# Will this change to a Trainium2 kernel pass its check?

The kernel runs 3 model parts in a row (f5, fnetb, gmlpl) on the 8 cores of one Trainium2 chip. It is written with Tile and Bass and kept as a source tree under src/, which a build step joins into one file. The check builds it, runs it in the instruction-level simulator with the race detector on, and compares the outputs with a reference. The source before the change passes.

## The change

~~~diff
--- a/src/f5/config.py
+++ b/src/f5/config.py
@@ -5,6 +5,6 @@
 EPS = 1e-6
 SCALE = 0.125
 PER_CORE = D // CORES
-WARM_FIRST, WARM_TURN, WARM_MIX, WARM_NORM, WARM_TOKENS = 16, 24, 8, 9, 10
-WARM_STEP = 5
+WARM_FIRST, WARM_TURN, WARM_MIX, WARM_NORM, WARM_TOKENS = 16, 24, 8, 8, 10
+WARM_STEP = 3
 
--- a/src/f5/front.py
+++ b/src/f5/front.py
@@ -27,9 +27,9 @@
     first.scale_by_act(2)
     first.scale(1)
     first.scale(3)
-    modulate.add_one(nc, s, early)
     first.finish(4)
     spread = rope.spread(nc, s, b)
+    modulate.add_one(nc, s, early)
     first.scale(5)
     first.scale(4)
     s.wait(nc.tensor, early.ready)
--- a/src/f5/rope.py
+++ b/src/f5/rope.py
@@ -13,7 +13,7 @@
     marks = []
     for t, two in enumerate((b.cos2, b.sin2)):
         src = b.cs[:, t, :, :].unsqueeze(3).unsqueeze(2).broadcast_to([128, KT, 2, 32, 2])
-        marks.append(s.up("pool", nc.gpsimd.tensor_copy(two[:, :, :].rearrange("p a (h i u) -> p a h i u", h=2, u=2), src)))
+        marks.append(s.up("act", nc.scalar.copy(two[:, :, :].rearrange("p a (h i u) -> p a h i u", h=2, u=2), src)))
     return marks
 def turn(nc, arena, s, b, consts, marks):
     for t, two in enumerate((b.cos2, b.sin2)):
@@ -22,8 +22,8 @@
             out = spare(arena, 2 + 3 * t + a // 2)[:, (a % 2) * 128 : (a % 2) * 128 + 128]
             last = nc.tensor.transpose(out, two[:, 2 * (2 - a // 2) + a % 2, :], consts.eye)
     s.up("pe", last)
-    s.keep(b.cs[:, :, :, :], by="pool")
-    s.keep(b.cos2[:, :, :], b.sin2[:, :, :], by="pe pool")
+    s.keep(b.cs[:, :, :, :], by="act")
+    s.keep(b.cos2[:, :, :], b.sin2[:, :, :], by="pe act")
 def take(nc, arena, s, b, bank, free=None):
     t, j = (bank - 2) // 3, (bank - 2) % 3
     dst = (b.cosT, b.sinT)[t][:, :].rearrange("p (c b i) -> p b c i", b=BLOCKS, i=BLOCK)[:, j]
--- a/src/fnetb/stages.py
+++ b/src/fnetb/stages.py
@@ -36,7 +36,7 @@
         if i == 0:
             stream.together(vectors.load(f, ins, 1))
             stream.hold()
-            stream.load(weights[0][6:] + up[:2] + down[:1])
+            stream.load(weights[0][6:] + up[:2])
             stream.hold(2)
             stream.load(up[2:])
             fed(k, i)
@@ -58,9 +58,9 @@
                 vectors.spread(nc, arena, s, f, consts)
             keep_warm(nc, arena, sections, consts, 6, WARM_SPREAD)
             stream.hold()
-            stream.load(down[1:2])
+            stream.load(down[:1])
             stream.hold(2)
-            stream.load(down[2:])
+            stream.load(down[1:])
             value_weights(stream, g, ins, me)
             small_loads(stream, g, own, ins, me)
             stream.hold(3)
~~~

## Review

The diff moves modulate.add_one after rope.spread in src/f5/front.py and moves the spread copies from gpsimd to scalar. This read asks what src/f5/front.py places around that hunk and what the code there waits on.

~~~text
$ cat -n src/f5/front.py | sed -n '1,75p'
1	from src.common.warm import warm
2	from src.f5 import modulate, rope
3	from src.f5.config import WARM_FIRST, WARM_TURN
4	from src.f5.ln1 import FirstNorm
5	SPARE = 384
6	def near(nc, arena, s, b, consts):
7	    consts.fill(nc, s)
8	    out = arena.bank(0, modulate.NEAR, at=SPARE)
9	    s.wait(nc.tensor, modulate.silu_cond(nc, s, b, consts, arena.bank16(1, 1, at=2 * SPARE)))
10	    mark = modulate.product(nc, s, b, b.w_near, modulate.NEAR, out)
11	    modulate.rows(nc, s, consts, b.near_part, arena.bank(1, 128, rows=modulate.NEAR, at=SPARE), b.near_rows, modulate.copy(nc, s, out, b.near_part, mark))
12	    s.keep(b.w_near[:, :], b.silu16[:, :], b.cond[:, :], by="pe act")
13	    s.keep(b.half[:, :], b.silu[:, :], b.near_rows[:, :], by="act")
14	    s.keep(b.near_part[:, :], *arena.banks(0), by="pe act")
15	def run(nc, arena, s, b, consts, early):
16	    turned = early.transpose(nc, s, arena.bank16(0, early.n, at=2 * SPARE + 32), consts)
17	    first = FirstNorm(nc, arena, s, b, consts)
18	    first.stats(0)
19	    first.stats_by_act(1)
20	    early.copy(nc, s, turned)
21	    first.stats(2)
22	    first.scale_by_act(0)
23	    first.stats(3)
24	    first.finish(1)
25	    first.stats_by_act(4)
26	    first.stats(5)
27	    first.scale_by_act(2)
28	    first.scale(1)
29	    first.scale(3)
30	    modulate.add_one(nc, s, early)
31	    first.finish(4)
32	    spread = rope.spread(nc, s, b)
33	    first.scale(5)
34	    first.scale(4)
35	    s.wait(nc.tensor, early.ready)
36	    warm(nc, arena, consts, 0, WARM_FIRST, cols=128, at=SPARE)
37	    for a, n in ((0, WARM_TURN), (1, 2), (3, 2), (5, 2), (2, 0)):
38	        first.turn(a)
39	        if n:
40	            warm(nc, arena, consts, 0, n, cols=128, at=SPARE)
41	    mod = modulate.total(nc, s, b, consts, arena.bank(1, modulate.NEAR, at=SPARE), b.near, 0, early.col("b_mod", 0, modulate.NEAR))
42	    last = first.turn(4, {1: mod})
43	    s.at(last, *arena.banks(0))
44	    rope.turn(nc, arena, s, b, consts, spread)
45	    first.keep()
46	    s.at(mod, b.mod[:, :])
47	    s.keep(b.near[:, :, :], consts.raw[:, :], consts.all[:, :], *arena.banks(*range(2, 8)), by="pe")
48	    s.keep(early.rows[:, :], early.cols[:, :], by="pe act dve pool")
~~~

Those lines show add_one at line 30 before finish(4), rope.spread at line 32, and a tensor wait on early.ready at line 35; they do not show semaphore counts. Which engine does modulate.add_one, named in the diff, run on, and what does it signal and wait for?

~~~text
$ cat -n src/f5/modulate.py | sed -n '1,70p'
1	from concourse import mybir
2	from src.f5.config import KD
3	ALU, ACTF = mybir.AluOpType, mybir.ActivationFunctionType
4	NEAR, FAR = 2 * KD, 4 * KD
5	ROWS = 16
6	def silu_cond(nc, s, b, consts, out):
7	    s.wait(nc.tensor, consts.filled)
8	    s.wait(nc.scalar, s.up("pe", nc.tensor.transpose(out, b.cond[:, :], consts.ones[0:1, 0:1])))
9	    s.up("act", nc.scalar.activation(b.silu[:, :], out, ACTF.Tanh, scale=0.5))
10	    s.wait(nc.scalar, s.up("act", nc.scalar.activation(b.half[:, :], out, ACTF.Identity, scale=0.5)))
11	    return s.up("act", nc.scalar.activation(b.silu16[:, :], b.silu[:, :], ACTF.Identity, bias=b.half[:, :], scale=b.half[:, :]))
12	def product(nc, s, b, w, n, out):
13	    for j in range(n):
14	        last = nc.tensor.matmul(out[:, j : j + 1], w[:, j * 128 : (j + 1) * 128], b.silu16[:, :], start=True, stop=True)
15	    return s.up("pe", last)
16	def copy(nc, s, out, part, mark):
17	    s.wait(nc.scalar, mark)
18	    return s.up("act", nc.scalar.copy(part[:, :], out))
19	def rows(nc, s, consts, part, turned, dst, copied):
20	    s.wait(nc.tensor, copied)
21	    s.wait(nc.scalar, s.up("pe", nc.tensor.transpose(turned, part[:, :], consts.eye32)))
22	    return s.up("act", nc.scalar.copy(dst[:, :], turned))
23	def add_one(nc, s, early):
24	    s.wait(nc.gpsimd, early.ready)
25	    for m in (1, 4):
26	        col = early.col("b_mod", 8 * m, KD)
27	        last = nc.gpsimd.tensor_scalar_add(col, col, 1.0)
28	    s.up("pool", last)
29	def total(nc, s, b, consts, out, every, first, bias):
30	    n = every.shape[1]
31	    for u in range(n):
32	        last = nc.tensor.matmul(out[:, ROWS * u : ROWS * (u + 1)], every[:, u, :], consts.stack32, start=True, stop=True)
33	    s.wait(nc.vector, s.up("pe", last))
34	    return s.up("dve", nc.vector.tensor_tensor(b.mod[:, first : first + ROWS * n], out, bias, ALU.add))
35	def turn(nc, s, b, consts, out, mark):
36	    s.wait(nc.tensor, mark)
37	    s.wait(nc.scalar, s.up("pe", nc.tensor.transpose(out, b.mod[:, :], consts.eye32)))
38	    s.keep(b.mod[:, :], consts.raw[:, :], by="pe dve")
39	    return s.up("act", nc.scalar.copy(b.modT[:, :], out), b.modT[:, :])
40	def gates(nc, arena, s, b, consts):
41	    for i, m in enumerate((2, 5)):
42	        for h in range(2):
43	            out = arena.bank(2 * i + h, 512, rows=b.gates.shape[0])
44	            for c in range(4):
45	                one = consts.eye32[0:48, 8 * m + 4 * h + c : 8 * m + 4 * h + c + 1].broadcast_to([48, b.gates.shape[0]])
46	                last = nc.tensor.matmul(out[:, c * 128 : (c + 1) * 128], one, b.modT[:, :], start=True, stop=True)
47	            engine, line, move = ((nc.scalar, "act", nc.scalar.copy), (nc.vector, "dve", nc.vector.tensor_copy))[h]
48	            s.wait(engine, s.up("pe", last))
49	            s.up(line, move(b.gates[:, i, h * 512 : (h + 1) * 512], out))
50	    s.keep(b.modT[:, :], consts.raw[:, :], by="pe")
51	    s.keep(b.gates[:, :, :], *arena.banks(*range(4)), by="pe act dve")
~~~

add_one runs on gpsimd and signals pool at modulate.py line 28, returning no mark; total's vector add at line 34 reads the b_mod columns that front.py line 41 passes it, after a wait on pe at line 33. Do FirstNorm methods, imported from src/f5/ln1.py at front.py line 4, put a pool increment behind add_one that pe or dve later waits on?

~~~text
$ cat -n src/f5/ln1.py | sed -n '1,75p'
1	from src.common.norm import ACTF, ALU, Norm
2	from src.f5.config import D, EPS, KD, KT
3	class FirstNorm:
4	    def __init__(self, nc, arena, s, b, consts):
5	        self.nc, self.arena, self.s, self.b, self.consts = nc, arena, s, b, consts
6	        self.known, self.ready, self.shift, self.squares = [None] * KT, [None] * KT, [None] * KT, None
7	    def stats(self, a):
8	        nc, s, b = self.nc, self.s, self.b
9	        norm = Norm(nc, s, EPS, b.stats6[:, a, :, :], b.mv6[:, a, :], b.rstd6[:, a, :], self.consts.minus_half[:, :])
10	        for j in range(2):
11	            norm.part(j, b.x[a][:, j * 512 : (j + 1) * 512])
12	        norm.finish()
13	        self.known[a], self.shift[a] = norm.ready, (b.mv6[:, a, 0:1], ALU.subtract)
14	    def stats_by_act(self, a):
15	        nc, s, b = self.nc, self.s, self.b
16	        total, minus = b.mv6[:, a, 0:1], b.nbias6[:, a, :]
17	        s.wait(nc.scalar, self.squares)
18	        s.wait(nc.scalar, s.up("act", nc.scalar.activation(b.junk[:, :], b.x[a], ACTF.Identity, accum_out=total)))
19	        s.wait(nc.scalar, s.up("act", nc.scalar.activation(minus, total, ACTF.Identity, scale=-1.0 / D)))
20	        self.squares = s.up("act", nc.scalar.activation(b.junk[:, :], b.x[a], ACTF.Square, bias=minus, accum_out=b.mv6[:, a, 1:2]))
21	        self.shift[a] = (minus, ALU.add)
22	    def finish(self, a):
23	        nc, s, b = self.nc, self.s, self.b
24	        var = b.mv6[:, a, 1:2]
25	        s.wait(nc.vector, self.squares)
26	        s.wait(nc.gpsimd, s.up("dve", nc.vector.tensor_scalar(var, var, 1.0 / D, EPS, ALU.mult, ALU.add)))
27	        self.known[a] = s.up("pool", nc.gpsimd.tensor_tensor(b.rstd6[:, a, :], var, self.consts.minus_half[:, :], ALU.pow))
28	    def scale(self, a):
29	        nc, s, b, (shift, op) = self.nc, self.s, self.b, self.shift[a]
30	        s.wait(nc.vector, self.known[a])
31	        self.ready[a] = s.up("dve", nc.vector.tensor_scalar(b.x[a], b.x[a], shift, b.rstd6[:, a, :], op, ALU.mult))
32	    def scale_by_act(self, a):
33	        nc, s, b = self.nc, self.s, self.b
34	        bias = b.nbias6[:, a, :]
35	        s.wait(nc.vector, self.known[a])
36	        s.wait(nc.scalar, s.up("dve", nc.vector.tensor_scalar(bias, self.shift[a][0], -1.0, b.rstd6[:, a, :], ALU.mult, ALU.mult)))
37	        self.ready[a] = s.up("act", nc.scalar.activation(b.x[a], b.x[a], ACTF.Identity, bias=bias, scale=b.rstd6[:, a, :]))
38	    def turn(self, a, busy={}):
39	        nc, s, b = self.nc, self.s, self.b
40	        s.wait(nc.tensor, self.ready[a])
41	        for k in sorted(range(KD), key=lambda k: k in busy):
42	            s.wait(nc.tensor, busy.get(k))
43	            out = self.arena.bank16(k, 128, at=a * 128)
44	            last = nc.tensor.transpose(out, b.x[a][:, k * 128 : (k + 1) * 128], self.consts.eye)
45	        return s.up("pe", last)
46	    def keep(self):
47	        b = self.b
48	        self.s.keep(*b.x.all(), b.junk[:, :], b.stats6[:, :, :, :], b.mv6[:, :, :], b.rstd6[:, :, :], b.nbias6[:, :, :], self.consts.minus_half[:, :], by="pe act dve pool")
~~~

ln1.py answers yes for the old order: finish(4) signals pool at line 27 after add_one, and scale(4) waits on it from vector at line 30; after the change add_one follows that increment. In src/f5/rope.py, do spread and its waits signal or wait on gpsimd anywhere that could order add_one again?

~~~text
$ cat -n src/f5/rope.py | sed -n '1,45p'
1	from concourse import mybir
2	from src.f5.config import BLOCK, BLOCKS, CORES, KT, T
3	ALU, ACTF = mybir.AluOpType, mybir.ActivationFunctionType
4	HALF = T // 2
5	BY_DVE = (2, 3)
6	def by_position(x):
7	    return x.rearrange("p (c b i) -> p c b i", b=BLOCKS, i=BLOCK)
8	def by_row(x):
9	    return x.rearrange("p (b c i) -> p c b i", b=BLOCKS, i=BLOCK)
10	def spare(arena, bank):
11	    return arena.bank16(bank, 256, at=768)
12	def spread(nc, s, b):
13	    marks = []
14	    for t, two in enumerate((b.cos2, b.sin2)):
15	        src = b.cs[:, t, :, :].unsqueeze(3).unsqueeze(2).broadcast_to([128, KT, 2, 32, 2])
16	        marks.append(s.up("pool", nc.gpsimd.tensor_copy(two[:, :, :].rearrange("p a (h i u) -> p a h i u", h=2, u=2), src)))
17	    return marks
18	def turn(nc, arena, s, b, consts, marks):
19	    for t, two in enumerate((b.cos2, b.sin2)):
20	        s.wait(nc.tensor, marks[t])
21	        for a in range(KT):
22	            out = spare(arena, 2 + 3 * t + a // 2)[:, (a % 2) * 128 : (a % 2) * 128 + 128]
23	            last = nc.tensor.transpose(out, two[:, 2 * (2 - a // 2) + a % 2, :], consts.eye)
24	    s.up("pe", last)
25	    s.keep(b.cs[:, :, :, :], by="pool")
26	    s.keep(b.cos2[:, :, :], b.sin2[:, :, :], by="pe pool")
27	def take(nc, arena, s, b, bank, free=None):
28	    t, j = (bank - 2) // 3, (bank - 2) % 3
29	    dst = (b.cosT, b.sinT)[t][:, :].rearrange("p (c b i) -> p b c i", b=BLOCKS, i=BLOCK)[:, j]
30	    src = spare(arena, bank).rearrange("p (c i) -> p c i", c=CORES)
31	    if bank in BY_DVE:
32	        return s.up("dve", nc.vector.tensor_copy(dst, src))
33	    s.wait(nc.scalar, free)
34	    return s.up("act", nc.scalar.copy(dst, src))
~~~

The vector add at modulate.py line 34 waits on pe alone, so the helper object s is read next for whether a wait on one mark issues waits on others too. Where in src/ are the methods up, wait, keep and at of that helper defined?

~~~text
$ grep -rnE 'def (up|wait|keep|at|spread|ready|copy|transpose|col)\(' src
src/common/section.py:6:    def up(self, line, ins, *final):
src/common/section.py:14:    def wait(self, engine, *marks):
src/common/section.py:18:    def at(self, mark, *tensors):
src/common/section.py:20:    def keep(self, *tensors, by):
src/common/columns.py:13:    def transpose(self, nc, s, out, consts):
src/common/columns.py:16:    def copy(self, nc, s, turned):
src/common/columns.py:24:    def col(self, name, k=0, n=1):
src/common/pieces.py:10:    def at(self, k, first, last):
src/common/pieces.py:22:    def at(self, k, first, last):
src/fnetb/vectors.py:6:def spread(nc, arena, s, f, consts):
src/fnetb/ffn.py:5:def up(nc, arena, s, f, cols, i, marks):
src/f5/modulate.py:16:def copy(nc, s, out, part, mark):
src/f5/rope.py:12:def spread(nc, s, b):
src/f5/ffn.py:6:def up(nc, arena, s, b, cols, marks):
src/f5/ln1.py:46:    def keep(self):
~~~

rope.py spread signals pool at line 16 and turn waits on it from tensor only at line 20; the change moves it to scalar. The grep placed up, wait, at and keep in src/common/section.py lines 6 to 20. Does wait there add anything beyond the one mark, such as a per-engine order that would cover add_one?

~~~text
$ cat -n src/common/section.py | sed -n '1,60p'
1	from contextlib import contextmanager
2	LINES = ("pe", "act", "dve", "pool", "dma")
3	class Section:
4	    def __init__(self, sems):
5	        self.sems, self.count, self.done, self.kept = sems, dict.fromkeys(sems, 0), {}, []
6	    def up(self, line, ins, *final):
7	        step = 16 if line == "dma" else 1
8	        self.count[line] += step
9	        ins.then_inc(self.sems[line], step)
10	        mark = (self.sems[line], self.count[line])
11	        if final:
12	            self.done.setdefault(mark, []).extend(final)
13	        return mark
14	    def wait(self, engine, *marks):
15	        for mark in marks:
16	            if mark is not None:
17	                engine.wait_ge(*mark)
18	    def at(self, mark, *tensors):
19	        self.done.setdefault(mark, []).extend(tensors)
20	    def keep(self, *tensors, by):
21	        self.kept.append((tensors, by))
22	    def close(self):
23	        for line, n in self.count.items():
24	            if n:
25	                self.done.setdefault((self.sems[line], n), [])
26	        for tensors, by in self.kept:
27	            for line in by.split():
28	                if self.count[line]:
29	                    self.done[(self.sems[line], self.count[line])].extend(tensors)
30	class Sections:
31	    def __init__(self, tc):
32	        self.tc, self.turn = tc, dict.fromkeys(LINES, 0)
33	        self.sems = {line: [tc.alloc_semaphore(f"{line}_{i}") for i in range(2)] for line in LINES}
34	    @contextmanager
35	    def open(self, name, lines):
36	        sems = {}
37	        for line in lines.split():
38	            sems[line] = self.sems[line][self.turn[line] % 2]
39	            self.turn[line] += 1
40	        s = Section(sems)
41	        with self.tc.tile_critical(name=name, done=s.done):
42	            yield s
43	            s.close()
~~~

section.py lines 14 to 17 show wait issuing one wait_ge per mark and nothing more, so no order on add_one is added there. The grep also pointed to src/common/columns.py. Does early.col give b_mod columns 0 to NEAR in the same tensor that add_one writes, and does early.ready name an earlier writer?

~~~text
$ cat -n src/common/columns.py | sed -n '1,40p'
1	from src.common.arena import BF16, F32
2	class Columns:
3	    def __init__(self, arena, region, name, parts):
4	        self.first, n = {}, 0
5	        for part, rows in parts:
6	            self.first[part], n = n, n + rows
7	        self.n = n
8	        self.rows = arena.place(name + "_rows", region.take([128, 128], BF16), [n, 128], BF16)
9	        self.cols = arena.place(name + "_cols", region.take([128, n], F32), [128, n], F32)
10	    def load(self, name, vector):
11	        first, n = self.first[name], vector.shape[0] // 128
12	        return (self.rows[first : first + n, :], vector.rearrange("(k p) -> k p", p=128))
13	    def transpose(self, nc, s, out, consts):
14	        self.out = out
15	        return s.up("pe", nc.tensor.transpose(out, self.rows[:, :], consts.eye[0 : self.n, 0 : self.n]))
16	    def copy(self, nc, s, turned):
17	        s.wait(nc.scalar, turned)
18	        self.ready = s.up("act", nc.scalar.copy(self.cols[:, :], self.out))
19	    def turn(self, nc, s, out, consts):
20	        turned = self.transpose(nc, s, out, consts)
21	        self.copy(nc, s, turned)
22	        s.at(turned, self.rows[:, :])
23	        s.at(self.ready, self.cols[:, :])
24	    def col(self, name, k=0, n=1):
25	        at = self.first[name] + k
26	        return self.cols[:, at : at + n]
~~~

columns.py line 26 slices the cols tile itself and line 18 sets ready on act before add_one, so add_one's write for m = 1 lies inside total's read if KD is 8. Who uses the changed WARM_STEP and WARM_NORM, and where is gpsimd work in src?

~~~text
$ grep -rnE 'KD, |KD =|^D\b|^D,|CORES.*= |WARM_STEP|WARM_NORM|front\.run|rope\.(spread|turn)|nc\.gpsimd\.|def (hold|load|together)|nc\.gpsimd,' src
src/gmlpl/stages.py:4:from src.fnetb.config import WARM_STEP
src/gmlpl/stages.py:15:            pulse = Pulse(nc, arena, s, consts, 0, WARM_STEP)
src/gmlpl/config.py:4:KD, KF, KT = D // 128, MINE // 128, T // 128
src/gmlpl/tables.py:8:        s.wait(nc.gpsimd, ready)
src/gmlpl/tables.py:10:            last = nc.gpsimd.tensor_copy(g.wp_turn[:, u, v * 128 : (v + 1) * 128], rows.rearrange("t (n u) -> t u n", u=2)[:, v, :])
src/gmlpl/project.py:2:from src.gmlpl.config import KD, KF, KT, MINE, T
src/gmlpl/gate.py:14:    s.wait(nc.gpsimd, s.up("dve", nc.vector.tensor_scalar_add(g.vmv[:, :, 1:2], g.vmv[:, :, 1:2], EPS)))
src/gmlpl/gate.py:15:    power = s.up("pool", nc.gpsimd.tensor_tensor(g.vrstd[:, :, :], g.vmv[:, :, 1:2], consts.minus_half[:, :].unsqueeze(1).broadcast_to([128, KT, 1]), ALU.pow))
src/gmlpl/plan.py:2:from src.gmlpl.config import D, DX, KD, KF, KT, MINE, ROWS, T
src/gmlpl/plan.py:8:        lay(Region(behind, zones["ffn"][0] + zones["ffn"][1] - behind), w_v=([128, KD, MINE], BF16), w_u=([128, KD, MINE], BF16), w_out=([128, KF, D], BF16),
src/gmlpl/plan.py:11:        lay(Region(*zones["act"]), _x0=([128, 4 * 384], BF16), hT=([128, KD, T], BF16), v=([128, KT, MINE], BF16), vn=([128, KT, MINE], BF16), uT=([128, KF, T], BF16),
src/gmlpl/loads.py:6:        stream.tc.nc.gpsimd.memset(row[:, :], 0.0)
src/common/norm.py:13:        s.wait(nc.gpsimd, s.up("dve", nc.vector.tensor_scalar_add(mv[:, 1:2], mv[:, 1:2], self.eps)))
src/common/norm.py:14:        self.ready = s.up("pool", nc.gpsimd.tensor_tensor(self.rstd, mv[:, 1:2], self.minus_half, ALU.pow))
src/common/stream.py:8:    def load(self, loads, queue=None):
src/common/stream.py:15:    def together(self, loads, queue=None):
src/common/stream.py:28:            s.up("pool", self.tc.nc.gpsimd.memset(consts.minus_half[:, :], -0.5))
src/common/stream.py:29:            self.tc.nc.gpsimd.nop().then_inc(self.sent, 1)
src/common/stream.py:33:    def hold(self, ahead=1):
src/common/consts.py:41:        self.filled = s.up("pool", nc.gpsimd.memset(self.ones[:, :], 1.0))
src/common/consts.py:42:        s.up("pool", nc.gpsimd.memset(self.minus_half[:, :], -0.5))
src/common/consts.py:43:        s.up("pool", nc.gpsimd.tensor_copy(self.all[:, 0:EARLY], self.raw[:, :]))
src/common/consts.py:47:        s.up("pool", nc.gpsimd.tensor_copy(self.all[:, EARLY:], self.raw_rest[:, :]))
src/common/columns.py:10:    def load(self, name, vector):
src/common/pieces.py:14:    def loads(self, src):
src/common/pieces.py:27:    def loads(self, src):
src/fnetb/stages.py:5:from src.fnetb.config import WARM_END, WARM_MIX, WARM_SHARE, WARM_SPREAD, WARM_STEP
src/fnetb/stages.py:26:                nc.gpsimd.tensor_copy(b.y_all[:, 384 * n : 384 * n + y.shape[1]], y[:, :])
src/fnetb/stages.py:50:                    pulse = Pulse(nc, arena, s, consts, 0, WARM_STEP)
src/fnetb/norm1.py:25:    s.wait(nc.gpsimd, *scaled)
src/fnetb/norm1.py:26:    s.wait(nc.gpsimd, s.up("pool", nc.gpsimd.tensor_tensor(f.res[:, :], f.zn[:, :], f.ga[:, :], ALU.mult)))
src/fnetb/norm1.py:27:    return marks, s.up("pool", nc.gpsimd.tensor_tensor(f.res[:, :], f.res[:, :], f.bab[:, :], ALU.add))
src/fnetb/config.py:3:KD, KF, SLOTS = D // 128, HALF_FF // 128, T // MINE
src/fnetb/config.py:7:WARM_MIX, WARM_NORM, WARM_END, WARM_STEP, WARM_SHARE, WARM_SPREAD = (12, 14), 3, 8, 4, 4, 5
src/fnetb/layer.py:4:from src.fnetb.config import EPS, WARM_NORM, WARM_STEP
src/fnetb/layer.py:12:    pulse = Pulse(nc, arena, s, consts, 2, WARM_STEP)
src/fnetb/layer.py:16:    warm(nc, arena, consts, 2, WARM_NORM)
src/fnetb/norm2.py:28:    s.wait(nc.gpsimd, s.up("pool", nc.gpsimd.tensor_scalar(f.x2[:, :], f.z[:, :], f.rstd2[:, :], None, ALU.mult)))
src/fnetb/norm2.py:29:    s.up("pool", nc.gpsimd.tensor_tensor(f.x2[:, :], f.x2[:, :], f.bb[:, :], ALU.add), f.x2[:, :])
src/fnetb/tables.py:6:            s.up("pool", nc.gpsimd.tensor_copy(dst, rows[:, :, 1 - b, j, :, :]))
(79 lines in all)
~~~

The grep shows WARM_STEP users in gmlpl and fnetb taking fnetb's config, and it cut off before the f5 values; norm.py line 14 puts stats pow on pool too. In src/f5/config.py, the file the diff edits, what are D and KD, so that column 8 of b_mod lies in total's range?

~~~text
$ cat -n src/f5/config.py | sed -n '1,20p'
1	T, D, FF, HEADS, E = 768, 1024, 2048, 16, 64
2	CORES = 8
3	OWN, BLOCK, BLOCKS = 96, 32, 3
4	KD, KF, KT = D // 128, FF // 128, T // 128
5	EPS = 1e-6
6	SCALE = 0.125
7	PER_CORE = D // CORES
8	WARM_FIRST, WARM_TURN, WARM_MIX, WARM_NORM, WARM_TOKENS = 16, 24, 8, 9, 10
9	WARM_STEP = 5
~~~

D is 1024 and KD is 1024/128 = 8, so add_one's first write covers b_mod columns 8 to 15 and total reads 0 to 15 with NEAR 16. Two other hunks move the load of down[:1] in src/fnetb/stages.py. Which holds and fed calls surround that load there?

~~~text
$ cat -n src/fnetb/stages.py | sed -n '12,75p'
12	        fnet.fed(k.nc, k.arena, s, k.f, k.cols, k.consts, i, k.stream)
13	    keep_warm(k.nc, k.arena, k.sections, k.consts, 2, WARM_END)
14	def run(k, me):
15	    nc, tc, arena, sections, stream, consts, ins, outs = k.nc, k.tc, k.arena, k.sections, k.stream, k.consts, k.ins, k.outs
16	    b, f, g, cols, own, weights = k.b, k.f, k.g, k.cols, k.own, k.weights
17	    for h in range(2):
18	        nc.vector.tensor_copy(f.xp[0:64, 384 * h : 384 * h + 384], b.y[h][0:64, :])
19	    up, down = weights[1][:3], weights[1][3:]
20	    stream.hold()
21	    stream.load(weights[0][5:6])
22	    for i in range(2):
23	        y0 = (b.y0[:, :, :],) if i == 0 else ()
24	        with open_to(tc, *(r[:, :] for r in f.mixr), *y0, sems=4 if i == 0 else 3, tied=False, stream="pair") as cc:
25	            for n, y in enumerate((*b.y, b.y_rest) if i == 0 else ()):
26	                nc.gpsimd.tensor_copy(b.y_all[:, 384 * n : 384 * n + y.shape[1]], y[:, :])
27	            with sections.open(f"mixed{i}", "pe act dve") as s:
28	                fnet.mixed(nc, arena, s, f, consts, i, stream)
29	            if i == 0:
30	                with sections.open("vectors0", "pe act") as s:
31	                    vectors.spread(nc, arena, s, f, consts)
32	            keep_warm(nc, arena, sections, consts, 4, WARM_MIX[i])
33	            to_sibling(tc, cc, [crossed(f.mixr[h], f.mixp[h]) for h in range(2)])
34	            if i == 0:
35	                to_first(tc, cc, y0_moves(b), 3, counted=False)
36	        if i == 0:
37	            stream.together(vectors.load(f, ins, 1))
38	            stream.hold()
39	            stream.load(weights[0][6:] + up[:2] + down[:1])
40	            stream.hold(2)
41	            stream.load(up[2:])
42	            fed(k, i)
43	        with open_to(tc, *(r[:, :] for r in f.recv), sems=3, tied=False, stream="pair") as cc:
44	            if i == 1:
45	                fed(k, i)
46	            to_sibling(tc, cc, [crossed(f.recv[h], f.part[h]) for h in range(2)])
47	        if i == 0:
48	            with open_to(tc, f.x1[:, :, :], sems=2) as cc:
49	                with sections.open("between", "pe dve pool") as s:
50	                    pulse = Pulse(nc, arena, s, consts, 0, WARM_STEP)
51	                    pulse.end(norm2.second_norm(nc, s, f, consts, 0, [x[:, :] for x in f.nx16], stream, pulse), WARM_SHARE)
52	                share_tokens(tc, cc, f.x1, [x[0:64, :] for x in f.nx16])
53	                stream.behind_sends(sections, consts)
54	                stored_by_first(tc, y0_stores(outs[0], b))
55	                with sections.open("residual", "pool") as s:
56	                    norm2.residual(nc, s, f)
57	            with sections.open("vectors1", "pe act") as s:
58	                vectors.spread(nc, arena, s, f, consts)
59	            keep_warm(nc, arena, sections, consts, 6, WARM_SPREAD)
60	            stream.hold()
61	            stream.load(down[1:2])
62	            stream.hold(2)
63	            stream.load(down[2:])
64	            value_weights(stream, g, ins, me)
65	            small_loads(stream, g, own, ins, me)
66	            stream.hold(3)
67	            other_weights(stream, g, ins, me)
~~~

Stages.py shows down[:1] moved from line 39 to the load after the hold at line 60, in the order before down[1:]; fed at line 42 runs between. In src/common/stream.py, where the earlier grep put load and hold, does a hold count loads or the sends so that the move could block a queue or let a wait be met early?

~~~text
$ cat -n src/common/stream.py | sed -n '1,60p'
1	RING = 8
2	class Stream:
3	    def __init__(self, tc):
4	        self.tc, self.n = tc, 0
5	        self.ring = [tc.alloc_semaphore(f"load_{i}") for i in range(RING)]
6	        self.pace, self.steps = tc.alloc_semaphore("pace"), 0
7	        self.sent, self.sends = tc.alloc_semaphore("sent"), 0
8	    def load(self, loads, queue=None):
9	        queue = queue or self.tc.nc.sync
10	        for dst, src in loads:
11	            sem = self.ring[self.n % RING]
12	            with self.tc.tile_critical(name=f"load_{self.n}", done={(sem, 16): [dst.tensor.ap()]}):
13	                queue.dma_start(out=dst, in_=src).then_inc(sem, 16)
14	            self.n += 1
15	    def together(self, loads, queue=None):
16	        sem = self.ring[self.n % RING]
17	        whole = {dst.tensor.name: dst.tensor.ap() for dst, _ in loads}
18	        with self.tc.tile_critical(name=f"load_{self.n}", done={(sem, 16 * len(loads)): list(whole.values())}):
19	            for dst, src in loads:
20	                (queue or self.tc.nc.sync).dma_start(out=dst, in_=src).then_inc(sem, 16)
21	        self.n += 1
22	    def step(self, engine):
23	        engine.nop().then_inc(self.pace, 1)
24	        self.steps += 1
25	    def behind_sends(self, sections, consts):
26	        self.sends += 1
27	        with sections.open("sent", "pool") as s:
28	            s.up("pool", self.tc.nc.gpsimd.memset(consts.minus_half[:, :], -0.5))
29	            self.tc.nc.gpsimd.nop().then_inc(self.sent, 1)
30	            s.keep(consts.minus_half[:, :], by="pool")
31	        with self.tc.tile_critical(name=f"behind_{self.sends}", done={}):
32	            self.tc.nc.sync.wait_ge(self.sent, self.sends)
33	    def hold(self, ahead=1):
34	        with self.tc.tile_critical(name=f"hold_{self.steps + ahead}", done={}):
35	            self.tc.nc.sync.wait_ge(self.pace, self.steps + ahead)
36	def chunks(w):
37	    return w.rearrange("(k p) n -> p k n", p=128)
~~~

Stream.py lines 33 to 35 show a hold counts pace steps alone, so moving down[:1] adds no load count to a hold. After the change, front.py and modulate.py leave add_one's pool increment unwaited before total. Does the race detector documented here judge by semaphore order rather than simulated time?

~~~text
$ grep -rnE '[Rr]ace|happens.before|vector clock' docs
(library or docs, not printed)
~~~

The docs listing did not show how the race detector judges order, so that question stays open. Weighing the lines read, the missing order between add_one on gpsimd and total on vector is the strongest hazard. Does the check on the changed kernel report a data race there?

## Verdict

1. The change moves add_one behind finish(4) in front.py, moves rope.spread to scalar, moves down[:1] to a later load, and lowers two warm constants.
2. add_one (modulate.py 24-28) adds 1.0 on gpsimd to b_mod columns 8 to 15, since KD is 1024/128 = 8. total (lines 32-34) reads b_mod columns 0 to 15 (NEAR = 2*8) on vector after a wait on pe.
3. Before, finish(4) signalled pool (ln1.py 27) after add_one on the same engine, and scale(4) waited on that mark from vector (line 30) before total. That wait covered add_one.
4. Now add_one follows that increment. Its own pool mark is not returned (line 28), and front.py 33-41 waits on marks of stats, finish(4), early.ready, the scales and total's matmul, which precede add_one or come from other engines that had not waited for a pool increment behind add_one. Spread, now on act, stands before add_one, and rope.turn waits on its marks only after total. Section.wait adds one wait_ge alone (section.py 14-17).
5. Spread on act: its keeps name act, and turn waits for its marks (rope.py 20). How the b.cs load reaches scalar was not read and is open.
6. Holds count pace steps (stream.py 33-35), so moving down[:1] alters no hold's count; the tile's slot and the warm-up uses were not read and stay open.
7. Step 4 weighs most: a write on gpsimd and a read on vector are unordered. Detector rules were not seen.

Forecast: data race.

## The check

~~~text
tile_stack_f5_fnetb_gmlpl.py: 47 modules, 1644 lines
E   concourse.bass_interp.WorkerRaceCondition: Worker process crashed during simulation: 1 (exit code 1), 3 (exit code 1), 4 (exit code 1), 5 (exit code 1), 6 (exit code 1), 8 (exit code 1)
E   Worker 1 raised bass_rust.RaceCondition: Single-core race (core 0)
E   READ(timed_kernel/early_cols_102) without proper synchronization with prior op WRITE(timed_kernel/early_cols_102) which is Pool instruction #15, but this READ is only synchronized with Pool instructions through #14.
E   Prior Instruction I-481 :  PL TensorScalarPtr wait:S[act_1]>=4 out=[dt.float32@timed_kernel/early_cols_102_set+8:[[51, 128], [1, 8]]] in=[dt.float32@timed_kernel/early_cols_102_set+8:[[51, 128], [1, 8]], 1] op0=AluOpType.add reverse0=False op1=AluOpType.bypass reverse1=False apply_transpose=False is_tensor_scalar_addr=False is_scalar_tensor_tensor=False is_tensor_tensor_scan=False negate_second_output=False  layer=timed_kernel
E   Current Instruction I-581 : DVE TensorTensor wait:S[pe_0]>=3 out=[dt.float32@timed_kernel/f5_mod_173_set:[[48, 128], [1, 16]]] in=[dt.float32@banks0_set+896:[[1024, 128], [1, 16]], dt.float32@timed_kernel/early_cols_102_set:[[51, 128], [1, 16]]] op=AluOpType.add  update:S[dve_1]++1 layer=timed_kernel
E   Prior WRITE AP: PhysicalAccessPattern(ap=[[51, 128], [1, 8]], offset=8, dtype=dt.float32, dynamic_ap_info=None, memref='timed_kernel/early_cols_102', memsetref='timed_kernel/early_cols_102_set', shape_register=None, bass_ap=None)
E   Current READ AP: PhysicalAccessPattern(ap=[[51, 128], [1, 16]], offset=0, dtype=dt.float32, dynamic_ap_info=None, memref='timed_kernel/early_cols_102', memsetref='timed_kernel/early_cols_102_set', shape_register=None, bass_ap=None)
E   Shadow view of prior WRITE:160
E   Shadow view of current READ:243
E   Prior Instruction Traceback:
E     File "test_sim_stack_f5_fnetb_gmlpl.py", line 1161, in test_tile_stack_f5_fnetb_gmlpl
E       _rtest()
E     File "test_sim_stack_f5_fnetb_gmlpl.py", line 867, in test_tile_stack_f5_fnetb_gmlpl
E       _ret = tile_stack_f5_fnetb_gmlpl_kernel(tc, ins, outs)
E     File "src/main.py:16, in tile_stack_f5_fnetb_gmlpl_kernel
E       schedule__run(tc, ins, outs)
E     File "src/schedule.py:37, in schedule__run
E       me = f5_stages__run(k)
E     File "src/f5/stages.py:17, in f5_stages__run
E       f5_front__run(nc, arena, s, b, consts, early)
E     File "src/f5/front.py:32, in f5_front__run
E       f5_modulate__add_one(nc, s, early)
E     File "src/f5/modulate.py:27, in f5_modulate__add_one
E       last = nc.gpsimd.tensor_scalar_add(col, col, 1.0)
E   Current Instruction Traceback:
E     File "test_sim_stack_f5_fnetb_gmlpl.py", line 1161, in test_tile_stack_f5_fnetb_gmlpl
E       _rtest()
E     File "test_sim_stack_f5_fnetb_gmlpl.py", line 867, in test_tile_stack_f5_fnetb_gmlpl
E       _ret = tile_stack_f5_fnetb_gmlpl_kernel(tc, ins, outs)
E     File "src/main.py:16, in tile_stack_f5_fnetb_gmlpl_kernel
E       schedule__run(tc, ins, outs)
E     File "src/schedule.py:37, in schedule__run
E       me = f5_stages__run(k)
E     File "src/f5/stages.py:17, in f5_stages__run
E       f5_front__run(nc, arena, s, b, consts, early)
E     File "src/f5/front.py:41, in f5_front__run
E       mod = f5_modulate__total(nc, s, b, consts, arena.bank(1, f5_modulate__NEAR, at=f5_front__SPARE), b.near, 0, early.col("b_mod", 0, f5_modulate__NEAR))
E     File "src/f5/modulate.py:34, in f5_modulate__total
E       return s.up("dve", nc.vector.tensor_tensor(b.mod[:, first : first + f5_modulate__ROWS * n], out, bias, f5_modulate__ALU.add))
E   caused by RuntimeError: in instruction I-581: OpDebugInfo(OpDebugInfoData { op_name: None, tensorizer_id: None, filename: Some("tile_stack_f5_fnetb_gmlpl.py"), lineno: Some(489), bass_funcname: Some("f5_modulate__total"), kernel_name: Some("test_tile_stack_f5_fnetb_gmlpl:timed_kernel"), 
E   (The other workers' errors are in this exception's `raised`, and on stderr.)
1 failed
~~~

## Finding the cause

The run failed with the race named in the trace: I-581 on vector reads early_cols columns 0 to 15 synchronized with Pool instructions only through #14, while I-481 is #15. A mark returned by add_one would let vector wait. Who else calls add_one or total?

~~~text
$ grep -rnE 'add_one|modulate\.total|b_mod|rope\.(spread|turn|take)|front\.run|early\.(cols|rows|turn)' src
src/schedule.py:25:    early = Columns(arena, const, "early", [("b_mod", 48), ("b_q", 1), ("b_k", 1), ("b_v", 1)])
src/f5/stages.py:17:            front.run(nc, arena, s, b, consts, early)
src/f5/project.py:19:    return marks, {bank: rope.take(nc, arena, s, b, bank, marks[bank]) for bank in range(2, 8)}
src/f5/project.py:78:                          (q[1][1], (b.cosT[:, :], b.sinT[:, :], b.qcos[:, :], b.qsin[:, :], early.cols[:, :], *arena.banks(2))),
src/f5/front.py:31:    spread = rope.spread(nc, s, b)
src/f5/front.py:32:    modulate.add_one(nc, s, early)
src/f5/front.py:41:    mod = modulate.total(nc, s, b, consts, arena.bank(1, modulate.NEAR, at=SPARE), b.near, 0, early.col("b_mod", 0, modulate.NEAR))
src/f5/front.py:44:    rope.turn(nc, arena, s, b, consts, spread)
src/f5/front.py:48:    s.keep(early.rows[:, :], early.cols[:, :], by="pe act dve pool")
src/f5/modulate.py:23:def add_one(nc, s, early):
src/f5/modulate.py:26:        col = early.col("b_mod", 8 * m, KD)
src/f5/attention.py:108:                mod = modulate.total(nc, s, b, consts, arena.bank(7, modulate.FAR, at=384), b.far, modulate.NEAR, early.col("b_mod", modulate.NEAR, modulate.FAR))
src/f5/attention.py:128:           early.cols[:, :], consts.all[:, :], *arena.banks(*range(8)), by="pe act dve")
src/f5/loads.py:15:    stream.together([early.load(name, ins["f5_" + name]) for name in ("b_mod", "b_q", "b_k", "b_v")], nc.scalar)
~~~

add_one is called at front.py line 32 alone in the listing, and total also at attention.py line 108, whose first column is NEAR. In src/f5/stages.py, where line 17 calls front.run, does the section open all of the pool, dve and act lines?

~~~text
$ cat -n src/f5/stages.py | sed -n '1,60p'
1	from src.common.exchange import gather_halves, open_to, scatter_columns, share_tokens, to_sibling
2	from src.common.warm import keep_warm
3	from src.f5 import attention, front, modulate, project, tail
4	from src.f5.config import D, WARM_MIX, WARM_TOKENS
5	from src.f5.loads import first_loads, own_rows
6	from src.fnetb import loads, tables, vectors
7	def run(k):
8	    nc, tc, arena, sections, stream, consts, ins = k.nc, k.tc, k.arena, k.sections, k.stream, k.consts, k.ins
9	    b, f, early, cols, weights = k.b, k.f, k.early, k.cols, k.weights
10	    first_loads(nc, stream, b, early, cols, consts, ins)
11	    me = nc.sync.partition_id()
12	    with open_to(tc, b.near[:, :, :]) as cc:
13	        with sections.open("near", "pe act dve pool") as s:
14	            front.near(nc, arena, s, b, consts)
15	        gather_halves(cc, b.near, b.near_rows[:, :])
16	        with sections.open("front", "pe act dve pool") as s:
17	            front.run(nc, arena, s, b, consts, early)
18	        with sections.open("consts", "pool") as s:
19	            consts.fill_rest(nc, s)
20	    with open_to(tc, b.mixR[:, :, :], b.far[:, :, :], sems=2) as cc:
21	        down = b.w_down.loads(ins["f5_w_down"])
22	        stream.hold()
23	        stream.load(b.w_o.loads(ins["f5_w_o"]) + b.w_up.loads(ins["f5_w_up"]) + down[:1])
24	        with sections.open("project", "pe act dve pool") as s:
25	            project.run(nc, arena, s, b, early, consts, stream)
26	        gather_halves(cc, b.far, b.far_rows[:, :], 1)
27	        nc.gpsimd.memset(b.rows[:, :], 0.0)
28	        stream.together([(b.rows[0:1, n * D : (n + 1) * D], ins[w].unsqueeze(0)) for n, w in enumerate(("f5_b_o", "f5_b_down"))])
29	        stream.together(own_rows(b, ins, me))
30	        stream.together(loads.token_tables(f, ins, me, 2 * (me // 2) + (me + 1) % 2))
31	        with sections.open("attention", "pe act dve pool") as s:
32	            attention.attend(nc, arena, b, consts, early, s)
33	        stream.hold()
34	        stream.load(down[1:] + weights[0][:5])
35	        scatter_columns(cc, b.mixR, b.mixT)
36	    with sections.open("permute", "pool") as s:
37	        tables.permute(nc, s, f)
38	    with sections.open("gates", "pe act dve") as s:
39	        modulate.gates(nc, arena, s, b, consts)
40	    with sections.open("columns", "pe act") as s:
41	        cols.turn(nc, s, arena.bank16(4, cols.n), consts)
42	        s.keep(consts.all[:, :], *arena.banks(4), by="pe act")
43	    keep_warm(nc, arena, sections, consts, 6, WARM_MIX)
44	    with open_to(tc, f.x0[:, :, :], f.xp[64:, :], sems=4) as cc:
45	        with sections.open("tail", "pe act dve pool") as s:
46	            tail.run(nc, arena, s, b, consts, cols, stream, f.rows)
47	        stream.together(vectors.load(f, ins, 0))
48	        with sections.open("tables", "pe act") as s:
49	            tables.turn(nc, arena, s, f, consts, 6)
50	        with sections.open("rest", "pe dve") as s:
51	            tail.rest(nc, arena, s, b, consts)
52	        keep_warm(nc, arena, sections, consts, 4, WARM_TOKENS)
53	        share_tokens(tc, cc, f.x0, [y[0:64, :] for y in b.y], 2)
54	        to_sibling(tc, cc, [[(f.xp[64:, 384 * h : 384 * h + 384], b.y[h][0:64, :]) for h in range(2)]])
55	    return me
~~~

stages.py line 16 opens the front section with pe, act, dve and pool lines, so a pool mark can be waited on there by vector. The fix returns add_one's mark and lets vector wait for it just before total. Does the changed kernel pass with that wait, with add_one still behind spread?

The message names a read of early_cols by I-581, the vector add of total (modulate.py line 34), columns 0 to 15, against I-481, the gpsimd add of add_one (line 27) on columns 8 to 15, which is Pool instruction #15 while the read is synchronized through #14 only. In the old order add_one preceded finish(4), whose pool increment (ln1.py line 27) scale(4) awaits from vector (line 30), so that wait covered add_one. The diff line that sets it off is the move of modulate.add_one behind first.finish(4) in front.py. add_one increments pool at modulate.py line 28 but returns no mark, so nothing read in front.py makes vector wait for it before total.

~~~diff
--- a/src/f5/front.py
+++ b/src/f5/front.py
@@ -29,7 +29,7 @@
     first.scale(3)
     first.finish(4)
     spread = rope.spread(nc, s, b)
-    modulate.add_one(nc, s, early)
+    added = modulate.add_one(nc, s, early)
     first.scale(5)
     first.scale(4)
     s.wait(nc.tensor, early.ready)
@@ -38,6 +38,7 @@
         first.turn(a)
         if n:
             warm(nc, arena, consts, 0, n, cols=128, at=SPARE)
+    s.wait(nc.vector, added)
     mod = modulate.total(nc, s, b, consts, arena.bank(1, modulate.NEAR, at=SPARE), b.near, 0, early.col("b_mod", 0, modulate.NEAR))
     last = first.turn(4, {1: mod})
     s.at(last, *arena.banks(0))
--- a/src/f5/modulate.py
+++ b/src/f5/modulate.py
@@ -25,7 +25,7 @@
     for m in (1, 4):
         col = early.col("b_mod", 8 * m, KD)
         last = nc.gpsimd.tensor_scalar_add(col, col, 1.0)
-    s.up("pool", last)
+    return s.up("pool", last)
 def total(nc, s, b, consts, out, every, first, bias):
     n = every.shape[1]
     for u in range(n):
~~~

The race on early_cols likely disappears, since vector then waits for add_one's own pool increment before total reads the columns. The check likely passes; the unread slots of down and the b.cs load remain a smaller risk.

~~~text
tile_stack_f5_fnetb_gmlpl.py: 47 modules, 1645 lines
Relative error of output 0 in the simulator: 2.421e-03
Relative error of output 1 in the simulator: 4.587e-03
Relative error of output 2 in the simulator: 6.136e-03
1 passed
~~~

The fix was run again with one part left out at a time (lines of the changed kernel):
- src/f5/front.py:32: needed; without it: E   NameError: name 'added' is not defined
- src/f5/front.py:41: needed; without it: E   concourse.bass_interp.WorkerRaceCondition: Worker process crashed during simulation: 2 (exit code 1), 4 (exit code 1), 7 (exit code 1)
- src/f5/modulate.py:28: needed; without it: E   concourse.bass_interp.WorkerRaceCondition: Worker process crashed during simulation: 2 (exit code 1), 3 (exit code 1), 4 (exit code 1), 5 (exit code 1)

## Why

In src/f5/front.py the change moved modulate.add_one behind first.finish(4). On gpsimd add_one writes, among others, columns 8 to 15 of b_mod in early_cols; modulate.total there reads columns 0 to 15 on vector. Before, finish(4) incremented pool after add_one, and scale(4) made vector wait for that increment. Afterwards that increment came first: the RaceCondition names add_one's write as Pool instruction #15 and total's read as synchronized only through #14. With add_one's mark returned and awaited by vector before total, the check passed, the rest of the change in place; without that wait a WorkerRaceCondition came back, whose printed line names no tile. In these versions this read held where vector had first waited for a pool increment at or after add_one's last write; it failed where those awaited all preceded that write.

Read before the verdict: src/f5/front.py:1-75, src/f5/modulate.py:1-70, src/f5/ln1.py:1-75, src/f5/rope.py:1-45, src/common/section.py:1-60, src/common/columns.py:1-40, src/f5/config.py:1-20, src/fnetb/stages.py:12-75, src/common/stream.py:1-60.
